# Will this change to a Trainium2 kernel pass its check?

The kernel runs 3 model parts in a row (vith, stable3, phimoe) on the 8 cores of one Trainium2 chip. It is written with Tile and Bass and kept as a source tree under src/, which a build step joins into one file. The check builds it, runs it in the instruction-level simulator with the race detector on, and compares the outputs with a reference. The source before the change passes.

## The change

~~~diff
--- a/src/vith/norm2.py
+++ b/src/vith/norm2.py
@@ -58,17 +58,19 @@
         (range(4, 8), k.dve, s.d_free, s.d_full, d, k.pd[d % 2]),
         (range(8, 10), k.dve, s.d_free, s.d_full, d + 1, k.pd[(d + 1) % 2]),
     ):
-        ps = blocks(slot, len(js), 256)
         pe.wait_ge(free, max(n - 1, 0))
-        for i in range(2):
-            op = flip(k, ps[:, :, i * 128 : i * 128 + 128], T.h2r[:, i], slice(0, 128), js, 10)
+        for x, j in enumerate(js):
+            for i in range(2):
+                lo = x % 2 * 256 + i * 128
+                op = pe.matmul(slot[:, x // 2, lo : lo + 128], T.h2r[:, i, j::10], T.eye[:], start=True, stop=True)
         op.then_inc(full, 1)
         eng.wait_ge(full, n + 1)
         for x, j in enumerate(js):
+            ps = slot[:, x // 2, x % 2 * 256 : x % 2 * 256 + 256]
             if eng is k.act:
-                op = eng.activation(out[:, j], ps[:, x], FN.Identity, scale=col(k, "g_m", j), bias=col(k, "b_m", j))
+                op = eng.activation(out[:, j], ps, FN.Identity, scale=col(k, "g_m", j), bias=col(k, "b_m", j))
             else:
-                op = eng.tensor_scalar(out[:, j], ps[:, x], col(k, "g_m", j), col(k, "b_m", j), OP.mult, OP.add)
+                op = eng.tensor_scalar(out[:, j], ps, col(k, "g_m", j), col(k, "b_m", j), OP.mult, OP.add)
         op.then_inc(free, 1)
     return a + 1, d + 2
 
--- a/src/vith/order.py
+++ b/src/vith/order.py
@@ -135,11 +135,16 @@
     a, d = norm2.columns(k, 6, a, d)
     norm2.send(k, a, d)
     norm2.add_bias(k, 6)
-    warm.keep_d(k, d, k.t.raw3[:, 0, 0].rearrange("p j c -> p (j c)")[:, :512], 12)
+    some = k.t.raw3[:, 0, 0].rearrange("p j c -> p (j c)")[:, :512]
+    warm.keep_d(k, d, some, 12)
     warm.table(k, FN.Gelu_apprx_tanh)
     for j in range(4, 6):
         weights.combine(k, j)
-    return norm2.first_columns(k, a, d)
+    a, d = norm2.first_columns(k, a, d)
+    k.pe.wait_ge(k.s.a_free, a - 1)
+    for _ in range(3):
+        k.pe.matmul(k.pa[a % 2][:, 0, :], k.t.eye[:], some, start=True, stop=True)
+    return a, d
 def fold(k, g, d):
     d = finish.fold_group(k, g, d)
     finish.give_credit(k, g, d)
~~~

## Review

The diff rewrites the transposes of first_columns in norm2.py and adds three matmuls to the end of a function in order.py. What do the surrounding lines of norm2.py say about h2r, the slots, the counts a and d, and their waits?

~~~text
$ cat -n src/vith/norm2.py | sed -n '1,80p'
1	from src.common import norm
2	from src.common.consts import col
3	from src.common.exchange import GAIN, push
4	from src.common.flip import blocks, flip
5	from src.common.stream import N
6	from src.common.types import FN, OP
7	from src.vith.config import GROUPS
8	ROWS = slice(0, 96)
9	def part(k, n, cols, after_d):
10	    k.dve.wait_ge(k.s.d_free, after_d)
11	    return norm.part(k, n, k.t.x1[:], ROWS, 1280, range(cols.start // 320, cols.stop // 320))
12	def rows(k, n, last):
13	    norm.root(k, n, ROWS, last)
14	    norm.center(k, n, k.t.x1[:], ROWS, k.t.h2[:])
15	def add_bias(k, n):
16	    s, T, pool = k.s, k.t, k.pool
17	    pool.wait_ge(s.ld[N["b_down"] % 16], 16 * (N["b_down"] // 16 + 1))
18	    pool.wait_ge(s.n_xn, n + 1)
19	    pool.tensor_tensor(T.x1[:], T.x1[:], T.b_down[:], OP.add).then_inc(s.xo, 1)
20	def columns(k, n, a, d):
21	    s, T, pe = k.s, k.t, k.pe
22	    pe.wait_ge(s.n_xn, n + 1)
23	    halves = blocks(k.pa[a % 2], 4, 96), blocks(k.pd[d % 2], 6, 96)
24	    pe.wait_ge(s.a_free, max(a - 1, 0))
25	    flip(k, halves[0], T.h2[:], ROWS, range(4), 10).then_inc(s.a_full, 1)
26	    pe.wait_ge(s.d_free, max(d - 1, 0))
27	    flip(k, halves[1], T.h2[:], ROWS, range(4, 10), 10).then_inc(s.d_full, 1)
28	    k.act.wait_ge(s.colf, 2)
29	    k.act.wait_ge(s.a_full, a + 1)
30	    k.dve.wait_ge(s.d_full, d + 1)
31	    for j in range(10):
32	        ps = (halves[0][:, j] if j < 4 else halves[1][:, j - 4]).rearrange("p (u i q) -> p u i q", u=3, i=2)
33	        if j < 4:
34	            op = k.act.activation(T.h2T[:, :, j], ps, FN.Identity, scale=col(k, "g_m", j), bias=col(k, "b_m", j))
35	        else:
36	            op = k.dve.tensor_scalar(T.h2T[:, :, j], ps, col(k, "g_m", j), col(k, "b_m", j), OP.mult, OP.add)
37	        if j in (3, 9):
38	            op.then_inc((s.a_free, s.d_free)[j == 9], 1)
39	    return a + 1, d + 1
40	def send_first(k, n):
41	    u = GROUPS[0]
42	    k.pool.wait_ge(k.s.n_xn, n + 1)
43	    push(k, k.t.h2r[:], k.t.h2[32 * u : 32 * u + 32, :], k.s.r_h20, k.s.t_h2, repeat="R (i p) n -> S (R p) i n", sizes={"i": 2})
44	def send(k, after_a, after_d):
45	    s, T = k.s, k.t
46	    k.pool.wait_ge(s.a_free, after_a)
47	    k.pool.wait_ge(s.d_free, after_d)
48	    for u, recv in zip(GROUPS[1:], (s.r_h21, s.r_h22)):
49	        push(k, T.all2[:, u], T.h2T[:, u], recv, s.t_h2, repeat="R p j i q -> S p R j i q")
50	def first_group(k):
51	    return k.t.all2[:, GROUPS[0]].rearrange("p r j i q -> p (r j i q)").rearrange("p (j n) -> p j n", j=10)
52	def first_columns(k, a, d):
53	    s, T, pe = k.s, k.t, k.pe
54	    pe.wait_ge(s.r_h20, GAIN)
55	    out = first_group(k)
56	    for js, eng, free, full, n, slot in (
57	        (range(4), k.act, s.a_free, s.a_full, a, k.pa[a % 2]),
58	        (range(4, 8), k.dve, s.d_free, s.d_full, d, k.pd[d % 2]),
59	        (range(8, 10), k.dve, s.d_free, s.d_full, d + 1, k.pd[(d + 1) % 2]),
60	    ):
61	        ps = blocks(slot, len(js), 256)
62	        pe.wait_ge(free, max(n - 1, 0))
63	        for i in range(2):
64	            op = flip(k, ps[:, :, i * 128 : i * 128 + 128], T.h2r[:, i], slice(0, 128), js, 10)
65	        op.then_inc(full, 1)
66	        eng.wait_ge(full, n + 1)
67	        for x, j in enumerate(js):
68	            if eng is k.act:
69	                op = eng.activation(out[:, j], ps[:, x], FN.Identity, scale=col(k, "g_m", j), bias=col(k, "b_m", j))
70	            else:
71	                op = eng.tensor_scalar(out[:, j], ps[:, x], col(k, "g_m", j), col(k, "b_m", j), OP.mult, OP.add)
72	        op.then_inc(free, 1)
73	    return a + 1, d + 2
~~~

Lines 52-73 show two slots of pd and one of pa, each fenced by free counts n - 1, while blocks and flip come from src/common/flip.py. What layout and what matmul form do they give, and does the new direct form address the same bytes?

~~~text
$ cat -n src/common/flip.py | sed -n '1,50p'
1	from src.common.types import BF
2	def blocks(slot, n, width):
3	    return slot[:, 0, : n * width // 2].bitcast(BF).rearrange("p (n w) -> p n w", n=n)
4	def flip(k, out, src, rows, js, n):
5	    for i, j in enumerate(js):
6	        op = k.pe.transpose(out[:, i, :], src[rows, j::n], k.t.eye[rows, rows])
7	    return op
~~~

Lines 52-73 of norm2.py leave open who comes before and after. The second hunk of the diff changes src/vith/order.py. Which calls stand ahead of the added matmuls, what follows first_columns, and where is raw3 last used before them?

~~~text
$ cat -n src/vith/order.py | sed -n '85,164p'
85	    cols, held = a, None
86	    def value_rows(t, a):
87	        return qkv.project(k, "v", t, a, 0, lambda k, a: (k.pa[a % 2], max(a - 1, cols)))
88	    for i in range(2):
89	        d = attend.row_max(k, 0, i, d, cols)
90	    a = value_rows(1, a)
91	    d = scored = attend.row_max(k, 0, 2, d, cols)
92	    for i in range(2, 4):
93	        a = value_rows(i, a)
94	    for n in range(4):
95	        if n < 3:
96	            d = attend.row_max(k, n + 1, 0, d, cols)
97	        d = lifted = attend.lift_part(k, n, d, scored)
98	        if n < 3:
99	            d = attend.row_max(k, n + 1, 1, d, cols)
100	        else:
101	            warm.keep_d(k, d, k.t.qkT[:, 0, :512], 2)
102	        a = attend.weights(k, n, 0, a, lifted)
103	        if n:
104	            d = attend.values(k, n - 1, d, held)
105	            if n == 2:
106	                out_proj.send_mix(k, 0, d)
107	        else:
108	            a = value_rows(4, a)
109	        if n < 3:
110	            d = scored = attend.row_max(k, n + 1, 2, d, cols)
111	        for j in range(1, 3):
112	            a = attend.weights(k, n, j, a, lifted)
113	            if n == 0 and j == 1:
114	                a = value_rows(5, a)
115	        held = a
116	    warm.keep_d(k, d, k.t.qkT[:, 0, :512], 5)
117	    d = attend.values(k, 3, d, held)
118	    return a, d
119	def owner(k, a, d):
120	    out_proj.send_mix(k, 1, d)
121	    warm.keep_d(k, d, k.t.qkT[:, 0, :512], 8)
122	    weights.combine(k, 0)
123	    a, d = out_proj.flip_mix(k, a, d)
124	    warm.keep_d(k, d, k.t.qkT[:, 0, :512], 2)
125	    after = a, d
126	    for j in range(1, 4):
127	        weights.combine(k, j)
128	    for cols in (slice(0, 640), slice(640, 960), slice(960, 1280)):
129	        d = out_proj.project(k, cols, d, *after)
130	        last = norm2.part(k, 6, cols, d)
131	    phimoe_load.first(k, d)
132	    norm2.rows(k, 6, last)
133	    norm2.send_first(k, 6)
134	    a = weights.bias(k, a)
135	    a, d = norm2.columns(k, 6, a, d)
136	    norm2.send(k, a, d)
137	    norm2.add_bias(k, 6)
138	    warm.keep_d(k, d, k.t.raw3[:, 0, 0].rearrange("p j c -> p (j c)")[:, :512], 12)
139	    warm.table(k, FN.Gelu_apprx_tanh)
140	    for j in range(4, 6):
141	        weights.combine(k, j)
142	    return norm2.first_columns(k, a, d)
143	def fold(k, g, d):
144	    d = finish.fold_group(k, g, d)
145	    finish.give_credit(k, g, d)
146	    return d
147	def mlp_groups(k, a, d):
148	    for f in range(HID):
149	        a = mlp.up(k, 0, GROUPS[0], f, a, d)
150	    weights.combine(k, 6)
151	    phimoe_load.middle(k, a)
152	    held = a
153	    for i in range(2):
154	        a, d = mlp.down(k, 0, i, a, d, held)
155	        mlp.send(k, 0, i, a, d)
156	    for f in range(HID):
157	        a = mlp.up(k, 1, GROUPS[1], f, a, d)
158	        if f % 2 == 0:
159	            weights.combine(k, 7 + f // 2)
160	    held = a
161	    sends = []
162	    for i in range(2):
163	        a, d = mlp.down(k, 1, i, a, d, held, None if i else lambda d: fold(k, 0, d))
164	        if i == 0:
~~~

The second hunk reads raw3 and eye on the tensor engine and writes pa, in the slot picked by the count a that first_columns returns. Where in src are raw3, the pa and pd tiles, and eye placed, written and read?

~~~text
$ grep -rnE 'raw3|\bpa\b|\bpd\b|\beye\b' src
src/stable3/plan.py:8:    "raw3": (101376, (128, 3, 2, 10, 320), BF, 0, 3),
src/stable3/finish.py:4:    s, T, pe, act, rows, slot = k.s, k.t, k.pe, k.act, slice(32 + 32 * g, 64 + 32 * g), k.pa[a % 2]
src/stable3/finish.py:9:        op = pe.matmul(slot[chunk(c), 0, :320], T.eye[:96, rows], T.y0[:, 320 * c : 320 * c + 320], start=False, stop=True)
src/stable3/weights.py:14:    act.activation(tmp, T.raw3[:, :, 0, j, :], FN.Copy, scale=col(k, "g_s", j)).then_inc(s.cb_a, 1)
src/stable3/weights.py:16:    dve.scalar_tensor_tensor(T.w3[:, j], T.raw3[:, :, 1, j, :], col(k, "g_s", 10 + j), tmp, OP.mult, OP.add).then_inc(s.cb_d, 1)
src/stable3/weights.py:23:    s, T, pe, act, slot = k.s, k.t, k.pe, k.act, k.pa[a % 2]
src/stable3/weights.py:31:            op = pe.matmul(slot[rows, b, :480], T.bcol[:, n, :], T.raw3[:, :, n // 10, n % 10, b * 160 : b * 160 + 160], start=n < 4, stop=n >= 16)
src/stable3/out_proj.py:6:    out = blocks(k.pa[a % 2], 3, 128)
src/stable3/out_proj.py:10:        op = pe.transpose(out[:, j, :], T.mix3[:, i, j * 128 : j * 128 + 128], T.eye[:])
src/stable3/out_proj.py:17:    eng, free, full, ps = ((k.act, s.a_free, s.a_full, k.pa), (k.dve, s.d_free, s.d_full, k.pd))[c % 2]
src/stable3/attend.py:11:    T, ps, n = k.t, k.pd[d % 2], (i + 1) * 128
src/stable3/attend.py:17:        pieces.append((ps[:, x, n - 128 : n], T.eye[:], T.low[:], False, True))
src/stable3/attend.py:20:    T, flat = k.t, blocks(k.pd[d % 2], 4, 128)
src/stable3/attend.py:23:    T, ps, n = k.t, k.pa[a % 2], (i + 1) * 128
src/stable3/attend.py:30:        pieces.append((ps[:, x, n - 128 : n], T.eye[:], T.lowT[:], False, True))
src/stable3/attend.py:34:    sums = k.pd[d % 2][:, 0, :324].rearrange("p (h e) -> p h e", e=81)
src/stable3/load.py:14:            load(k, f"{n}{h}", t.raw3[:, i, h], I[f"stable3_w_{n}"][h * 1280 : h * 1280 + 1280, :].rearrange("(p j) n -> p j n", p=128))
src/stable3/qkv.py:28:    slot, parts = k.pa[n % 2], {"qk": (0, 1), "v": (2,)}[part]
src/stable3/qkv.py:67:    out = blocks(k.pa[a % 2], 8, 128)
src/stable3/qkv.py:71:        op = k.pe.transpose(out[:, i, :], T.qk3[:, t, i, :], T.eye[:])
src/common/flip.py:6:        op = k.pe.transpose(out[:, i, :], src[rows, j::n], k.t.eye[rows, rows])
src/common/warm.py:5:        k.pe.matmul(k.pd[1][:, 0, :128], k.t.eye[:], k.t.eye[:], start=True, stop=True)
src/common/warm.py:9:        k.pe.matmul(k.pd[d % 2][:, 0, :], k.t.eye[:], data, start=True, stop=True)
src/common/arena.py:26:    k.pa, k.pd = ([nc.alloc_psum_tensor(f"{r}{i}", [128, 2, 512], mybir.dt.float32) for i in range(2)] for r in ("pa", "pd"))
src/common/arena.py:28:    return (k.pa[0], k.pd[0], k.pa[1], k.pd[1])[a % 4], max(a - 3, 0)
src/common/sections.py:3:        "eye low lowT one_row sel cols colf eps st mv rcp upper one_all zero b_qkv row_qkv bcol_a hT xn w_raw w_qkv xs qk v "
src/common/sections.py:5:        "bcol rows4 angles raw3 w3 tmp3 alln hn w_o3 gates gates_f chosen chosen_b count route pick pick_g back gates_all "
src/common/sections.py:10:        "eye low lowT sel colf eps st mv rcp y0 row3 rows4 w3 hn w_o3 pick w_gate0 w_gate1 w_gate1b w_upm cs sn P3a0 P3a1 "
src/common/sections.py:16:    return [getattr(k.t, n)[:] for n in TILES[name]] + [p[:] for p in k.pa + k.pd]
src/common/consts.py:4:    "eye": (0, (128, 128), BF, 0, 8),
src/common/consts.py:24:    pool.affine_select(t.eye[:], t.zero[:], pattern=[[-1, 128]], compare_op=OP.not_equal, fill=1.0, base=0, channel_multiplier=1).then_inc(s.cst, 1)
src/common/consts.py:48:            op = dve.tensor_reduce(t.sel[:, i, i * 16 : i * 16 + 16], t.eye[:].rearrange("p (r q) -> p q r", q=16), AX.X, OP.add)
src/common/fold.py:11:    s, pe, dve, slot = k.s, k.pe, k.dve, k.pd[d % 2]
src/common/softmax.py:17:        op = k.pe.transpose(blocks[:, i, :], src, k.t.eye[:])
src/vith/norm2.py:23:    halves = blocks(k.pa[a % 2], 4, 96), blocks(k.pd[d % 2], 6, 96)
src/vith/norm2.py:57:        (range(4), k.act, s.a_free, s.a_full, a, k.pa[a % 2]),
src/vith/norm2.py:58:        (range(4, 8), k.dve, s.d_free, s.d_full, d, k.pd[d % 2]),
src/vith/norm2.py:59:        (range(8, 10), k.dve, s.d_free, s.d_full, d + 1, k.pd[(d + 1) % 2]),
src/vith/mlp.py:13:    ps = k.pa[a % 2][:, 0, :256]
src/vith/mlp.py:36:        eng, free, full, n, ring = ((k.act, s.a_free, s.a_full, a, k.pa), (k.dve, s.d_free, s.d_full, d, k.pd))[c]
(76 lines in all)
~~~

flip.py lines 2-6 pack bf16 blocks in bank 0, whereas the diff uses both fp32 banks for the slots of four blocks. In order.py, phimoe_load.first (131), send (136) and combine stand before the new matmuls, phimoe_load.middle (151) after. The raw3 list was cut at 40 lines. Where do h2r, all2, h2T and the vith tiles lie, by offset, and who in src/vith touches raw3, h2r and all2?

~~~text
$ grep -rnE '^    "[a-zA-Z0-9_]+": \(|raw3|h2r|all2' src/vith
src/vith/norm2.py:43:    push(k, k.t.h2r[:], k.t.h2[32 * u : 32 * u + 32, :], k.s.r_h20, k.s.t_h2, repeat="R (i p) n -> S (R p) i n", sizes={"i": 2})
src/vith/norm2.py:49:        push(k, T.all2[:, u], T.h2T[:, u], recv, s.t_h2, repeat="R p j i q -> S p R j i q")
src/vith/norm2.py:51:    return k.t.all2[:, GROUPS[0]].rearrange("p r j i q -> p (r j i q)").rearrange("p (j n) -> p j n", j=10)
src/vith/norm2.py:64:            op = flip(k, ps[:, :, i * 128 : i * 128 + 128], T.h2r[:, i], slice(0, 128), js, 10)
src/vith/mlp.py:22:        tokens = T.all2[:, u, :, j].rearrange("p r i q -> p i r q") if g else first_group(k)[:, j]
src/vith/order.py:138:    warm.keep_d(k, d, k.t.raw3[:, 0, 0].rearrange("p j c -> p (j c)")[:, :512], 12)
src/vith/plan.py:3:    "b_qkv": (2848, (1, 3, 160), BF, 0, 0),
src/vith/plan.py:4:    "row_qkv": (3808, (128, 3, 160), BF, 0, 0),
src/vith/plan.py:5:    "bcol_a": (4768, (128, 10, 32), BF, 0, 0),
src/vith/plan.py:6:    "hT": (16384, (128, 10, 768), BF, 0, 0),
src/vith/plan.py:7:    "xn": (31744, (128, 2, 1280), BF, 0, 0),
src/vith/plan.py:8:    "w_raw": (44544, (128, 3, 10, 160), BF, 0, 0),
src/vith/plan.py:9:    "w_qkv": (54144, (128, 3, 10, 160), BF, 0, 0),
src/vith/plan.py:10:    "xs": (190336, (128, 6, 1280), BF, 0, 0),
src/vith/plan.py:11:    "qk": (36864, (128, 6, 4, 128), BF, 0, 1),
src/vith/plan.py:12:    "v": (63744, (128, 6, 2, 81), BF, 0, 1),
src/vith/plan.py:13:    "qkT": (65696, (128, 4, 768), BF, 0, 1),
src/vith/plan.py:14:    "P": (16384, (128, 2, 6, 768), BF, 1, 1),
src/vith/plan.py:15:    "w_o": (75776, (128, 10, 1280), BF, 0, 2),
src/vith/plan.py:16:    "w_up": (139776, (128, 10, 640), BF, 0, 4),
src/vith/plan.py:17:    "w_down": (152576, (128, 5, 1280), BF, 0, 5),
src/vith/plan.py:18:    "own": (165376, (96, 1280), BF, 0, 2),
src/vith/plan.py:19:    "b_o": (205696, (96, 1280), BF, 0, 2),
src/vith/plan.py:20:    "b_down": (208256, (96, 1280), BF, 0, 3),
src/vith/plan.py:21:    "xo": (190336, (96, 1280), F32, 1, 2),
src/vith/plan.py:22:    "got": (167936, (96, 8, 160), BF, 1, 2),
src/vith/plan.py:23:    "mix": (170496, (128, 6, 160), BF, 1, 2),
src/vith/plan.py:24:    "mT": (172416, (128, 10, 96), BF, 2, 2),
src/vith/plan.py:25:    "h2": (174336, (96, 1280), BF, 2, 2),
src/vith/plan.py:26:    "h2T": (176896, (128, 3, 10, 2, 16), BF, 2, 4),
src/vith/plan.py:27:    "x1": (178816, (96, 1280), F32, 2, 6),
src/vith/plan.py:28:    "all2": (16384, (128, 3, 8, 10, 2, 16), BF, 2, 4),
src/vith/plan.py:29:    "h2r": (183936, (128, 2, 1280), BF, 2, 3),
src/vith/plan.py:30:    "hid0": (50944, (128, 5, 256), BF, 3, 5),
src/vith/plan.py:31:    "hid1": (53504, (128, 5, 256), BF, 3, 4),
src/vith/plan.py:32:    "part0": (56064, (128, 1280), BF, 3, 4),
src/vith/plan.py:33:    "part1": (58624, (128, 1280), BF, 3, 6),
src/vith/plan.py:34:    "part2": (61184, (128, 1280), BF, 3, 6),
src/vith/plan.py:35:    "inbox": (64256, (128, 2, 2, 1280), BF, 3, 6),
src/vith/plan.py:36:    "y0": (183936, (96, 1280), BF, 4, 8),
(42 lines in all)
~~~

order.py line 138 calls warm.keep_d with raw3 ahead of the added matmuls. Does keep_d in src/common/warm.py wait on anything, and what reads follow?

~~~text
$ cat -n src/common/warm.py | sed -n '1,25p'
1	def start(k, count):
2	    k.pe.wait_ge(k.s.cst, 2)
3	    k.pe.wait_ge(k.s.cst_d, 1)
4	    for _ in range(count):
5	        k.pe.matmul(k.pd[1][:, 0, :128], k.t.eye[:], k.t.eye[:], start=True, stop=True)
6	def keep_d(k, d, data, count):
7	    k.pe.wait_ge(k.s.d_free, max(d - 1, 0))
8	    for _ in range(count):
9	        k.pe.matmul(k.pd[d % 2][:, 0, :], k.t.eye[:], data, start=True, stop=True)
10	def table(k, fn):
11	    k.act.wait_ge(k.s.cst_d, 1)
12	    k.act.activation(k.t.mv[:, 0, 7:8], k.t.eps[:, 0:1], fn)
~~~

order.py lines 131 and 151 call phimoe_load.first and phimoe_load.middle around the new raw3 reads. What do these functions load and on which semaphore counts do they wait, so that the last reader of raw3 can be compared with the first overwrite?

~~~text
$ grep -rnE . src/phimoe/load.py
1:import concourse.bass as bass
2:from src.common.exchange import GAIN, SENT
3:from src.common.stream import load
4:from src.phimoe import experts
5:from src.phimoe.config import PIECES
6:from src.phimoe.plan import FIRST
7:from src.vith.load import column
8:def early(k):
9:    column(k, "g_p", k.ins["phimoe_g_m"])
10:    column(k, "b_p", k.ins["phimoe_b_m"])
11:    gates = k.ins["phimoe_gates"].rearrange("(i p) x -> p i x", p=128)
12:    load(k, "gates", k.t.gates[:], gates[:, :, bass.ds(k.pid * 2, 2)])
13:    load(k, "gates_all", k.t.gates_all[:], gates)
14:def piece(k, n, x, i, window):
15:    T, m = k.t, 16 // PIECES
16:    w = k.ins[f"phimoe_w_{n}"][x].rearrange("(p j) n -> p j n", p=128)[:, m * i : m * i + m]
17:    load(k, f"{n}{x}{i}", experts.block(k, n, x, slice(m * i, m * i + m)), w, window=window)
18:def first(k, after_d):
19:    k.sp.wait_ge(k.s.d_full, after_d)
20:    for n, name in enumerate(FIRST):
21:        if n == 1:
22:            k.sp.wait_ge(k.s.r_h22, GAIN)
23:        piece(k, "gate", int(name[4]), int(name[5]), 16 if n < 1 else 3)
24:def middle(k, after_a):
25:    k.sp.wait_ge(k.s.a_free, after_a)
26:    k.sp.wait_ge(k.s.cb_d, 10)
27:    k.sp.wait_ge(k.s.r_in0, 2 * GAIN)
28:    for i in range(PIECES - 2, PIECES):
29:        piece(k, "gate", 1, i, 3)
30:    for i in range(2):
31:        for x in range(2):
32:            piece(k, "up", x, i, 3)
33:def middle_b(k):
34:    k.sp.wait_ge(k.s.r_n1, GAIN)
35:    for i in range(2, PIECES):
36:        for x in range(2):
37:            piece(k, "up", x, i, 3)
38:def late_b(k, after_d):
39:    t, w = k.t, k.ins["phimoe_w_down"]
40:    for sem in (k.s.t_p1, k.s.t_p2, k.s.t_q1):
(54 lines in all)
~~~

keep_d (warm.py 6-9) waits on d_free alone and then writes bank 0 of pd. In src/phimoe/load.py lines 18-23, the first piece of FIRST starts on sp after d_full, the others after r_h22 as well. raw3 is at 101376 with 38400 bytes per partition, by its shape in plan.py line 8. Do the phimoe tiles or FIRST lie in raw3's first 1024 bytes?

~~~text
$ grep -rnE '^ +"(w_gate[^"]*|w_up[^"]*|w_dn[^"]*|w_down[^"]*|w3|tmp3|alln|hn|raw3|qk3|P3[^"]*|pick[^"]*|w_o3|bcol|mix3|cs|sn|angles|xq|hp|got3|route)": \(|^FIRST|^PIECES|^def block|^def stack' src
src/stable3/plan.py:4:    "bcol": (11776, (128, 20, 32), BF, 0, 2),
src/stable3/plan.py:5:    "cs": (15616, (128, 4, 20), BF, 0, 7),
src/stable3/plan.py:6:    "sn": (15776, (128, 4, 20), BF, 0, 7),
src/stable3/plan.py:7:    "angles": (15936, (128, 2, 4, 10), BF, 0, 7),
src/stable3/plan.py:8:    "raw3": (101376, (128, 3, 2, 10, 320), BF, 0, 3),
src/stable3/plan.py:9:    "w3": (31744, (128, 10, 3, 320), BF, 2, 7),
src/stable3/plan.py:10:    "tmp3": (195456, (128, 2, 960), F32, 2, 3),
src/stable3/plan.py:11:    "alln": (190336, (128, 2, 8, 10, 32), BF, 4, 6),
src/stable3/plan.py:12:    "hn": (200576, (128, 10, 512), BF, 4, 7),
src/stable3/plan.py:13:    "w_o3": (16384, (128, 3, 2560), BF, 5, 7),
src/stable3/plan.py:14:    "P3a0": (53504, (128, 2, 384), BF, 5, 7),
src/stable3/plan.py:15:    "P3a1": (55040, (128, 2, 384), BF, 5, 7),
src/stable3/plan.py:16:    "P3b0": (56576, (128, 2, 512), BF, 5, 7),
src/stable3/plan.py:17:    "P3b1": (186496, (128, 2, 512), BF, 6, 7),
src/stable3/plan.py:19:    "qk3": (141312, (128, 4, 8, 128), BF, 5, 7),
src/stable3/plan.py:24:    "mix3": (4768, (128, 4, 384), BF, 4, 7),
src/common/flip.py:2:def blocks(slot, n, width):
src/vith/plan.py:16:    "w_up": (139776, (128, 10, 640), BF, 0, 4),
src/vith/plan.py:17:    "w_down": (152576, (128, 5, 1280), BF, 0, 5),
src/vith/plan.py:40:FIRST = ["x0a", "x0b", "x1", "w_q", "w_k", "b_q", "b_k", "x2", "x3", "x4", "x5", "w_v", "b_v", "g_a", "b_a"]
src/phimoe/experts.py:21:def block(k, n, x, b):
src/phimoe/config.py:4:PIECES = 8
src/phimoe/plan.py:12:    "route": (11936, (128, 72), F32, 4, 8),
src/phimoe/plan.py:13:    "pick": (12224, (128, 2, 128), BF, 4, 8),
src/phimoe/plan.py:14:    "pick_g": (12736, (128, 2, 128), BF, 4, 8),
src/phimoe/plan.py:16:    "w_gate0": (75776, (128, 16, 448), BF, 3, 8),
src/phimoe/plan.py:17:    "w_gate1": (90112, (128, 12, 448), BF, 3, 8),
src/phimoe/plan.py:18:    "w_gate1b": (100864, (128, 4, 448), BF, 4, 8),
src/phimoe/plan.py:19:    "w_upm": (104448, (128, 2, 16, 448), BF, 4, 8),
src/phimoe/plan.py:20:    "w_dn_b": (62720, (128, 3, 2048), BF, 7, 8),
src/phimoe/plan.py:21:    "w_dn_a": (31744, (128, 4, 2048), BF, 8, 8),
src/phimoe/plan.py:40:FIRST = [f"gate0{i}" for i in range(PIECES)] + [f"gate1{i}" for i in range(PIECES - 2)]
~~~

order.py lines 140-141 run weights.combine(4) and (5) before the added reads, and 127, 150 and 159 run others. What do src/stable3/weights.py lines 1-40 read and write, and is any write into raw3 or unordered with the tensor engine?

~~~text
$ cat -n src/stable3/weights.py | sed -n '1,40p'
1	from src.common.consts import COLS, col
2	from src.common.stream import N
3	from src.common.types import FN, OP
4	def combine(k, j):
5	    s, T, act, dve = k.s, k.t, k.act, k.dve
6	    if j == 0:
7	        act.wait_ge(s.colf, 3)
8	        for n in ("q0", "k0", "v0"):
9	            act.wait_ge(s.ld[N[n] % 16], 16 * (N[n] // 16 + 1))
10	        for n in ("q1", "k1", "v1"):
11	            dve.wait_ge(s.ld[N[n] % 16], 16 * (N[n] // 16 + 1))
12	    act.wait_ge(s.cb_d, max(j - 1, 0))
13	    tmp = T.tmp3[:, j % 2].rearrange("p (s c) -> p s c", s=3)
14	    act.activation(tmp, T.raw3[:, :, 0, j, :], FN.Copy, scale=col(k, "g_s", j)).then_inc(s.cb_a, 1)
15	    dve.wait_ge(s.cb_a, j + 1)
16	    dve.scalar_tensor_tensor(T.w3[:, j], T.raw3[:, :, 1, j, :], col(k, "g_s", 10 + j), tmp, OP.mult, OP.add).then_inc(s.cb_d, 1)
17	def bias_columns(k):
18	    n = N["b_s"]
19	    k.dve.wait_ge(k.s.ld[n % 16], 16 * (n // 16 + 1))
20	    lo = COLS["b_s"][0]
21	    k.dve.tensor_copy(k.t.bcol[:, :, 0], k.t.cols[:, lo : lo + 20])
22	def bias(k, a):
23	    s, T, pe, act, slot = k.s, k.t, k.pe, k.act, k.pa[a % 2]
24	    pe.wait_ge(s.colf, 3)
25	    for n in ("q0", "q1", "k0", "k1", "v0", "v1"):
26	        pe.wait_ge(s.ld[N[n] % 16], 16 * (N[n] // 16 + 1))
27	    pe.wait_ge(s.a_free, max(a - 1, 0))
28	    for b in range(2):
29	        for n in range(20):
30	            rows = slice(32 * (n % 4), 32 * (n % 4) + 32)
31	            op = pe.matmul(slot[rows, b, :480], T.bcol[:, n, :], T.raw3[:, :, n // 10, n % 10, b * 160 : b * 160 + 160], start=n < 4, stop=n >= 16)
32	    op.then_inc(s.a_full, 1)
33	    act.wait_ge(s.a_full, a + 1)
34	    act.copy(T.row3[:], slot[:, :, :480]).then_inc(s.a_free, 1)
35	    return a + 1
~~~

The added matmuls write pa[a % 2] after first_columns, and order.py line 149 goes to mlp.up with the same a. On what counts does src/vith/mlp.py wait before it writes that slot, and what does it read of all2?

~~~text
$ cat -n src/vith/mlp.py | sed -n '1,50p'
1	from src.common.consts import col
2	from src.common.exchange import GAIN, SENT, scatter_tile
3	from src.common.stream import N
4	from src.common.types import FN
5	from src.vith.config import HID, KT
6	from src.vith.norm2 import first_group
7	def hidden(k, g):
8	    return (k.t.hid0, k.t.hid1)[g % 2]
9	def part(k, m):
10	    return ((k.t.part0[:], k.s.t_p0), (k.t.part1[:], k.s.t_p1), (k.t.part2[:], k.s.t_p2))[m % 3]
11	def up(k, g, u, f, a, d):
12	    s, T, pe = k.s, k.t, k.pe
13	    ps = k.pa[a % 2][:, 0, :256]
14	    if f == 0:
15	        if g:
16	            pe.wait_ge((s.r_h21, s.r_h22)[g - 1], GAIN)
17	        pe.wait_ge(s.ld[N["w_up"] % 16], 16 * (N["w_up"] // 16 + 1))
18	    pe.wait_ge(s.a_free, max(a - 1, 0))
19	    for j in range(KT):
20	        if g == f == 0 and j in (0, 4, 8):
21	            pe.wait_ge((s.a_free, s.d_free)[j > 0], (a, d - 1, d)[j // 4])
22	        tokens = T.all2[:, u, :, j].rearrange("p r i q -> p i r q") if g else first_group(k)[:, j]
23	        op = pe.matmul(ps, T.w_up[:, j, f::HID], tokens, start=j == 0, stop=j == KT - 1)
24	    op.then_inc(s.a_full, 1)
25	    k.act.wait_ge(s.a_full, a + 1)
26	    k.act.activation(hidden(k, g)[:, f, :], ps, FN.Gelu_apprx_tanh, bias=col(k, "b_up", f)).then_inc(s.a_free, 1)
27	    return a + 1
28	def down(k, g, i, a, d, after_a, between=None):
29	    s, T, pe = k.s, k.t, k.pe
30	    m = 2 * g + i
31	    room, sent = part(k, m)
32	    pe.wait_ge(s.ld[N["w_down"] % 16], 16 * (N["w_down"] // 16 + 1))
33	    for c in range(2):
34	        if c and between:
35	            d = between(d)
36	        eng, free, full, n, ring = ((k.act, s.a_free, s.a_full, a, k.pa), (k.dve, s.d_free, s.d_full, d, k.pd))[c]
37	        ps = ring[n % 2]
38	        pe.wait_ge(free, max(n - 1, 0))
39	        for h in range(2):
40	            lo = c * 640 + h * 320
41	            for f in range(HID):
42	                if c == h == 0:
43	                    pe.wait_ge(s.a_free, after_a - HID + 1 + f)
44	                op = pe.matmul(ps[:, h, :320], hidden(k, g)[:, f, i * 128 : i * 128 + 128], T.w_down[:, f, lo : lo + 320], start=f == 0, stop=f == HID - 1)
45	        op.then_inc(full, 1)
46	        eng.wait_ge(full, n + 1)
47	        if m >= 3:
48	            eng.wait_ge(sent, SENT * (m // 3))
49	        out = room[:, c * 640 : c * 640 + 640].rearrange("p (h n) -> p h n", h=2)
50	        (eng.copy if eng is k.act else eng.tensor_copy)(out, ps[:, :, :320]).then_inc(free, 1)
~~~

raw3 stays untouched by w_gate1 (90112 plus 12*448*2 = 100864, below 101376); w_gate1b does overlap it. mlp.up line 18 waits a_free again. Still open: several start=True matmuls per fp32 bank. What does the documentation say of start, banks and zeroing?

~~~text
$ grep -rnE 'start ?= ?True|start flag|start=|zero region|pending.?zero|accumulat.*bank|bank.*accumulat' docs
(library or docs, not printed)
~~~

In first_columns the diff newly fills bank 1 of the pa slot and of the first pd slot, and columns (norm2.py 22) puts a wait on n_xn in front of the tensor engine. Who increments n_xn, and on which engine?

~~~text
$ grep -rnE 'n_xn|after_d\b|def (project|part|center|root|room|ring)|max\([ad] - 3' src
src/stable3/out_proj.py:4:def flip_mix(k, i, a, after_d):
src/stable3/out_proj.py:7:    pe.wait_ge(s.d_free, after_d)
src/stable3/out_proj.py:15:def project(k, i, c, n, after_a):
src/stable3/out_proj.py:36:def send(k, i, h, after_a, after_d):
src/stable3/out_proj.py:44:    k.pool.wait_ge(s.d_free, after_d)
src/stable3/attend.py:22:def weights(k, i, b, a, after_d):
src/stable3/attend.py:24:    k.pe.wait_ge(k.s.d_free, after_d)
src/stable3/qkv.py:26:def project(k, part, t, n, js=range(KT)):
src/common/norm.py:2:def part(k, n, x, rows, width, quarters):
src/common/norm.py:7:def root(k, n, rows, last):
src/common/norm.py:18:def center(k, n, x, rows, out):
src/common/norm.py:21:    k.dve.tensor_scalar(out, x, mv[:, 0:1], mv[:, 2:3], OP.subtract, OP.mult).then_inc(k.s.n_xn, 1)
src/common/arena.py:28:    return (k.pa[0], k.pd[0], k.pa[1], k.pd[1])[a % 4], max(a - 3, 0)
src/common/sems.py:7:    "n_st", "n_ag", "n_sd", "n_rs", "n_xn",
src/vith/norm2.py:9:def part(k, n, cols, after_d):
src/vith/norm2.py:10:    k.dve.wait_ge(k.s.d_free, after_d)
src/vith/norm2.py:18:    pool.wait_ge(s.n_xn, n + 1)
src/vith/norm2.py:22:    pe.wait_ge(s.n_xn, n + 1)
src/vith/norm2.py:42:    k.pool.wait_ge(k.s.n_xn, n + 1)
src/vith/norm2.py:44:def send(k, after_a, after_d):
src/vith/norm2.py:47:    k.pool.wait_ge(s.d_free, after_d)
src/vith/mlp.py:9:def part(k, m):
src/vith/mlp.py:52:def send(k, g, i, after_a, after_d):
src/vith/mlp.py:58:    k.pool.wait_ge(s.d_free, after_d)
src/vith/order.py:44:    def project(a):
src/vith/finish.py:14:def give_credit(k, g, after_d):
src/vith/finish.py:15:    k.pool.wait_ge(k.s.d_free, after_d)
src/vith/finish.py:22:def norm_group(k, n, g, after_d):
src/vith/finish.py:25:    k.dve.wait_ge(k.s.d_free, after_d)
src/vith/finish.py:33:    k.pe.wait_ge(s.n_xn, n + 1)
src/vith/out_proj.py:10:    pool.wait_ge(s.n_xn, 6)
src/vith/out_proj.py:13:def send_mix(k, u, after_d):
src/vith/out_proj.py:15:    k.pool.wait_ge(k.s.d_free, after_d)
src/vith/out_proj.py:31:def project(k, cols, d, after_a, after_d):
src/vith/out_proj.py:35:    pe.wait_ge(s.d_free, max(d - 1, after_d))
src/vith/embed.py:12:def center(k, t, after_a):
src/vith/embed.py:17:    pe.wait_ge(s.n_xn, t + 1)
src/vith/qkv.py:5:def project(k, part, t, a, after_a, ring=deep):
src/phimoe/experts.py:60:def ring(k, q, a, d):
src/phimoe/norm.py:4:def root(k, n, after_a):
(52 lines in all)
~~~

The docs lines say start=True clears only flags and leaves data, and that a closed group allows another in the bank. norm.py 21 increments n_xn on dve; the grep did not show which engine reads the projection slots, so earlier bank 1 users of pd rest on counts. Does the check confirm that nothing fires?

## Verdict

1. The change replaces bf16 transposes packed in bank 0 by identity matmuls with fp32 output, over both banks of the pa slot and the first pd slot and bank 0 of the second pd slot, and adds three matmuls into pa[a % 2].
2. Layout: x // 2 selects the bank and x % 2 * 256 + i * 128 the column; four blocks of 256 fill 2 * 512 exactly, and the two blocks of the last slot fill bank 0. Output is h2r transposed, as in flip.py 6. The docs say start=True clears bits, not data, and each group closes itself.
3. Bank 1 of pa: weights.bias used it at count a - 2 (weights.py 31-34). norm2.py 62 waits a_free at a - 1, after that copy. For pd the waits are d - 1 and d; older cross-ring users were not read in full, but out_proj.py 35 shows the same two-slot count. Likely closed.
4. Added matmuls: with the returned a, the slot's last user has count a - 2, and the wait is a - 1. mlp.py 18 makes the same wait.
5. raw3 bytes 101376 to 102400: weights.bias already waited for the loads. load.first ends at 90112 + 10752 = 100864. w_gate1b overlaps these bytes (w_upm, from 104448, only later bytes of raw3), but middle waits for a_free after mlp.up, which follows on the tensor engine.
6. The overwrite of raw3 weighs most, and it is ordered by step 5. The tile-allocation side of older remote writes was not read and stays open, but a hazard there is unlikely.

Forecast: passes.

## The check

~~~text
tile_stack_vith_stable3_phimoe.py: 45 modules, 1780 lines
Relative error of output 0 in the simulator: 3.503e-03
Relative error of output 1 in the simulator: 5.013e-03
Relative error of output 2 in the simulator: 6.033e-03
1 passed
~~~

## What the pass rests on

The check passed, so no hazard fired in the run, which does not show why. The added matmuls overwrite a pa slot that columns (norm2.py 31-38) read on act. Is the a_free wait in the changed order.py alone ahead of them, and what else stands between?

~~~text
$ cat -n src/vith/order.py | sed -n '119,156p'
119	def owner(k, a, d):
120	    out_proj.send_mix(k, 1, d)
121	    warm.keep_d(k, d, k.t.qkT[:, 0, :512], 8)
122	    weights.combine(k, 0)
123	    a, d = out_proj.flip_mix(k, a, d)
124	    warm.keep_d(k, d, k.t.qkT[:, 0, :512], 2)
125	    after = a, d
126	    for j in range(1, 4):
127	        weights.combine(k, j)
128	    for cols in (slice(0, 640), slice(640, 960), slice(960, 1280)):
129	        d = out_proj.project(k, cols, d, *after)
130	        last = norm2.part(k, 6, cols, d)
131	    phimoe_load.first(k, d)
132	    norm2.rows(k, 6, last)
133	    norm2.send_first(k, 6)
134	    a = weights.bias(k, a)
135	    a, d = norm2.columns(k, 6, a, d)
136	    norm2.send(k, a, d)
137	    norm2.add_bias(k, 6)
138	    some = k.t.raw3[:, 0, 0].rearrange("p j c -> p (j c)")[:, :512]
139	    warm.keep_d(k, d, some, 12)
140	    warm.table(k, FN.Gelu_apprx_tanh)
141	    for j in range(4, 6):
142	        weights.combine(k, j)
143	    a, d = norm2.first_columns(k, a, d)
144	    k.pe.wait_ge(k.s.a_free, a - 1)
145	    for _ in range(3):
146	        k.pe.matmul(k.pa[a % 2][:, 0, :], k.t.eye[:], some, start=True, stop=True)
147	    return a, d
148	def fold(k, g, d):
149	    d = finish.fold_group(k, g, d)
150	    finish.give_credit(k, g, d)
151	    return d
152	def mlp_groups(k, a, d):
153	    for f in range(HID):
154	        a = mlp.up(k, 0, GROUPS[0], f, a, d)
155	    weights.combine(k, 6)
156	    phimoe_load.middle(k, a)
~~~

Line 144 holds the one added wait. Between columns and line 146 the tensor engine also meets the waits in warm.py 7 and in norm2.py 54 and 61 (r_h20, a_free one lower, d_free), none of which names the last act activation of columns. Does the race detector report the slot without line 144?

Line 144 orders the three added matmuls behind the act activation in norm2.columns (norm2.py 34-38), which reads bank 0 of the same pa slot two counts earlier. The tensor engine's other waits there are a_free at one count less, r_h20, and d_free, whose increments in columns come from dve work that does not wait for that activation. Without line 144, the matmuls should be an unordered write against the act read, a RaceCondition naming that pa tile.

~~~diff
--- a/src/vith/order.py
+++ b/src/vith/order.py
@@ -141,7 +141,6 @@
     for j in range(4, 6):
         weights.combine(k, j)
     a, d = norm2.first_columns(k, a, d)
-    k.pe.wait_ge(k.s.a_free, a - 1)
     for _ in range(3):
         k.pe.matmul(k.pa[a % 2][:, 0, :], k.t.eye[:], some, start=True, stop=True)
     return a, d
~~~

PSUM bank conflict: the race detector should report a PsumBankConflict between an added matmul of order.py's owner, writing bank 0 of a pa slot, and an act activation from norm2.columns line 34 reading it.

~~~text
tile_stack_vith_stable3_phimoe.py: 45 modules, 1779 lines
E   concourse.bass_interp.WorkerRaceCondition: Worker process crashed during simulation: 2 (exit code 1), 4 (exit code 1), 7 (exit code 1)
E   Worker 2 raised bass_rust.PsumBankConflict: PSUM bank conflict (core 1): PE WRITE(pa0) and the earlier Activation READ(pa0) both use PSUM bank 0, partitions 0-31, and nothing orders them: the earlier instruction is Activation instruction #59 and engine PE is only synchronized with Activation instructions through #55. Two engines may not access one 2048-byte PSUM bank within the same 32-partition quadrant at the same time, reads included and whether or not their bytes overlap (here partitions 0-127 on Activation and 0-127 on PE): the bank is one single-ported RAM per partition and the hardware does not arbitrate. On trn2 the NEFF runs to completion and NRT reports TRAINIUM_NC_ERROR_TYPE_PSUM_COLLISION (NRT_EXEC_COMPLETED_WITH_ERR, code 1004), a colliding read can return corrupted data and a colliding Activation or DVE write is mostly dropped; measured for every pairing of a PE write, an Activation read or write and a DVE read or write in one block, clean across quadrants and across banks. Order the two with a semaphore wait, or put them on different banks. (neuron-cc's scheduler f
E   Prior Instruction I-1442 : ACT Activation out=[dt.bfloat16@timed_kernel/h2T_132_set+96:[[960, 128], [320, 3], [1, 32]]] in=[dt.bfloat16@pa0_set+288:[[2048, 128], [1, 96]], dt.float32@timed_kernel/colf_101_set+33:[[117, 128], [1, 1]], dt.float32@timed_kernel/colf_101_set+23:[[117, 128], [1, 1]], 0] func=ActivationFunctionType.Identity  update:S[a_free]++1 layer=timed_kernel
E   Current Instruction I-1516 :  PE Matmult out=[dt.float32@pa0_set:[[1024, 128], [1, 512]]] in=[dt.bfloat16@timed_kernel/raw3_150_set:[[19200, 128], [1, 512]], dt.bfloat16@timed_kernel/eye_94_set:[[128, 128], [1, 128]]] start_tensor_calc=True stop_tensor_calc=True tile_size=(128, 128) tile_position=(0, 0)  layer=timed_kernel
E   Prior READ AP: PhysicalAccessPattern(ap=[[2048, 128], [1, 96]], offset=288, dtype=dt.bfloat16, dynamic_ap_info=None, memref='pa0', memsetref='pa0_set', shape_register=None, bass_ap=None)
E   Current WRITE AP: PhysicalAccessPattern(ap=[[1024, 128], [1, 512]], offset=0, dtype=dt.float32, dynamic_ap_info=None, memref='pa0', memsetref='pa0_set', shape_register=None, bass_ap=None)
E   Prior Instruction Traceback:
E     File "test_sim_stack_vith_stable3_phimoe.py", line 1161, in test_tile_stack_vith_stable3_phimoe
E       _rtest()
E     File "test_sim_stack_vith_stable3_phimoe.py", line 867, in test_tile_stack_vith_stable3_phimoe
E       _ret = tile_stack_vith_stable3_phimoe_kernel(tc, ins, outs)
E     File "src/main.py:13, in tile_stack_vith_stable3_phimoe_kernel
E       schedule__run(common_kernel__open_kernel(tc, ins, outs))
E     File "src/schedule.py:27, in schedule__run
E       a, d = vith_order__owner(k, a, d)
E     File "src/vith/order.py:135, in vith_order__owner
E       a, d = vith_norm2__columns(k, 6, a, d)
E     File "src/vith/norm2.py:34, in vith_norm2__columns
E       op = k.act.activation(T.h2T[:, :, j], ps, common_types__FN.Identity, scale=common_consts__col(k, "g_m", j), bias=common_consts__col(k, "b_m", j))
E   Current Instruction Traceback:
E     File "test_sim_stack_vith_stable3_phimoe.py", line 1161, in test_tile_stack_vith_stable3_phimoe
E       _rtest()
E     File "test_sim_stack_vith_stable3_phimoe.py", line 867, in test_tile_stack_vith_stable3_phimoe
E       _ret = tile_stack_vith_stable3_phimoe_kernel(tc, ins, outs)
E     File "src/main.py:13, in tile_stack_vith_stable3_phimoe_kernel
E       schedule__run(common_kernel__open_kernel(tc, ins, outs))
E     File "src/schedule.py:27, in schedule__run
E       a, d = vith_order__owner(k, a, d)
E     File "src/vith/order.py:145, in vith_order__owner
E       k.pe.matmul(k.pa[a % 2][:, 0, :], k.t.eye[:], some, start=True, stop=True)
E   (The other workers' errors are in this exception's `raised`, and on stderr.)
1 failed
~~~

## Why

The added matmuls in src/vith/order.py overwrite bank 0 of pa[a % 2], which act reads in norm2.columns (src/vith/norm2.py line 34). The wait on a_free at a - 1 orders them behind that read, and the check passed. With only this wait removed, the run failed on pa0 with PsumBankConflict: PE was synchronized with Activation instructions only through #55, while the earlier read was #59, which increments a_free. The runs do not isolate the new form of the transposes, the raw3 overlap or the waits in first_columns.

In these runs, tensor engine writes into the pa slot that act had read in norm2.columns held behind an a_free wait covering the last such read, and the added ones failed when their wait was removed.

Read before the verdict: src/vith/norm2.py:1-80, src/common/flip.py:1-50, src/vith/order.py:85-164, src/common/warm.py:1-25, src/stable3/weights.py:1-40, src/vith/mlp.py:1-50.
